# Will this change to a Trainium2 kernel pass its check?

The kernel runs 3 model parts in a row (gemma1b, dsv2, olmo1) on the 8 cores of one Trainium2 chip. It is written with Tile and Bass and kept as a source tree under src/, which a build step joins into one file. The check builds it, runs it in the instruction-level simulator with the race detector on, and compares the outputs with a reference. The source before the change passes.

## The change

~~~diff
--- a/src/gemma1b/out.py
+++ b/src/gemma1b/out.py
@@ -75,7 +75,8 @@
 def _send(k, g, scale, ready):
     k.dve.wait(k.m["x1 gained", g], ready)
     a = tt(k.dve, k.sb[f"h_src{g}"][:], norm_room(k, g)[1], over_tiles(scale, KT), ALU.mult)
-    k.m["hT", g] = k.exchange.gather(k.sb[f"hT{g}"][:], k.sb[f"h_src{g}"][:], "R p k t -> S p R k t", after=[a])
+    before = [k.m["hT", 0]] if g == 1 else []
+    k.m["hT", g] = k.exchange.gather(k.sb[f"hT{g}"][:], k.sb[f"h_src{g}"][:], "R p k t -> S p R k t", after=[a, *before])
     return a
 def second_end(k, g, bank):
     scale = k.sb["n_scale"][:, own(g)]
--- a/src/gemma1b/turn_x.py
+++ b/src/gemma1b/turn_x.py
@@ -1,7 +1,6 @@
 import concourse.bass as bass
 from src.common.kit import ACT, ALU, F32
-from src.common.norms import over_tokens
-from src.common.ops import activate, copy, mm, rsqrt, ts, tt, turn
+from src.common.ops import activate, copy, mm, rsqrt, ts, turn
 from src.gemma1b.config import EPS, KT, OWN
 SHARE = (0, 2, 4, 6, 8)
 TURN = (0, 7, 6)
@@ -22,9 +21,10 @@
     k.pe.wait(k.m["x"][2], k.banks.free[bank])
     for kt in tiles_:
         t = turn(k, k.banks.turn(bank, 128, 128, 128 * (kt - 4 * n)), k.sb["x_tok"][:, 2, bass.ds(kt, 128, step=KT)], k.c["ident"], mark=kt == tiles_[-1])
-    k.dve.wait(t)
-    src = k.banks.turn(bank, 128, 128 * len(tiles_)).rearrange("p (k t) -> p k t", k=len(tiles_))
-    e = tt(k.dve, k.sb["xT"][:, 4 * n : tiles_[-1] + 1, 256:384], src, over_tokens(k.g["g_a"][:, 4 * n : tiles_[-1] + 1], 128), ALU.mult)
+    k.act.wait(t, k.m["g_a"])
+    for kt in tiles_:
+        src, gain = k.banks.turn(bank, 128, 128, 128 * (kt - 4 * n)), k.g["g_a"][:, kt : kt + 1]
+        e = activate(k, k.sb["xT"][:, kt, 256:384], src, ACT.Copy, scale=gain)
     k.banks.free[bank] = e
     k.m.setdefault("xT rest", []).append(e)
 def pick(k):
--- a/src/phases/attention.py
+++ b/src/phases/attention.py
@@ -13,9 +13,9 @@
     inputs.load_tables(k)
     act_tables.use(k, "exp")
     consts.fill(k)
-    inputs.load_own(k)
     inputs.pad(k)
     consts.load_gains(k)
+    inputs.load_own(k)
     consts.load_rotation(k)
     d_inputs.load_small(k)
     consts.load_tables(k)
@@ -29,7 +29,7 @@
     inputs.load_x48(k)
     for k0 in (0, 3, 6):
         inputs.load_up(k, "w_up", 0, k0, k0 + 3)
-    inputs.load_up(k, "w_gate", 1, 0, 5)
+    inputs.load_up(k, "w_gate", 1, 0, 9)
 def turn_and_project_keys(k):
     warm(k, 8, 5)
     consts.first_gain(k)
@@ -50,15 +50,16 @@
         qkv.keys(k, kt)
 def first_queries(k):
     turn_x.token_ew(k, 0, 2)
+    turn_x.own_ew(k, 0, 7)
+    warm(k, 4, 5)
     qkv.scales(k, "k", 0)
     qkv.rotate(k, "k", 0, 0)
-    qkv.project(k, "q", 0)
-    turn_x.own_ew(k, 0, 7)
     qkv.scales(k, "k", 1)
     qkv.rotate(k, "k", 1, 1)
+    qkv.project(k, "q", 0)
+    qkv.scales(k, "q", 0)
+    tables.build_queries(k, 1, 0)
     qkv.turn_rotated(k, "k", 0, 0)
-    tables.build_queries(k, 1, 0)
-    qkv.scales(k, "q", 0)
     qkv.turn_rotated(k, "k", 1, 1)
     qkv.rotate(k, "q", 0, 0)
     turn_x.token_squares(k, 2)
@@ -67,51 +68,48 @@
     qkv.project(k, "v", 0)
     qkv.turn_rotated(k, "q", 0, 0)
     qkv.values(k, 0)
+    turn_x.turn_rest(k, 1, 4)
     attend.scores(k, 0, 2)
+    attend.softmax(k, 0, 2)
     qkv.project(k, "v", 1)
-    turn_x.turn_rest(k, 1, 6)
-    turn_x.turn_rest(k, 2, 4)
+    turn_x.turn_rest(k, 2, 6)
     qkv.values(k, 1)
-    attend.softmax(k, 0, 2)
     turn_x.token_ew(k, 2, 3)
     qkv.project(k, "k", 2)
     attend.turn_probs(k, 0, 5)
     qkv.scales(k, "k", 2)
     attend.mix(k, 0, 7)
-    qkv.rotate(k, "k", 2, 1)
+    qkv.project(k, "q", 1)
     out.partial(k, 0, ((0, 0, 3, False), (2, 3, 2, True), (3, 5, 2, False), (5, 7, 2, True)))
 def second_queries(k):
+    qkv.rotate(k, "k", 2, 1)
     turn_x.own_ew(k, 1, 7)
-    qkv.project(k, "q", 1)
     tables.build_queries(k, 1, 1)
-    qkv.turn_rotated(k, "k", 2, 1)
     qkv.scales(k, "q", 1)
     qkv.rotate(k, "q", 1, 0)
+    qkv.project(k, "v", 2)
+    qkv.turn_rotated(k, "k", 2, 1)
+    qkv.values(k, 2)
     consts.turn_gains(k, 5)
-    turn_x.own_x(k, 0)
-    qkv.project(k, "v", 2)
-    qkv.turn_rotated(k, "q", 1, 0)
-    attend.scores(k, 1, 3)
-    qkv.values(k, 2)
-    attend.softmax(k, 1, 3)
+    turn_x.own_x(k, 2)
 def residual(k):
     out.over_heads(k, 0, 0)
-    out.first_norm(k, 0, 6)
+    out.first_norm(k, 0, 3)
     out.second_start(k, 0)
-    attend.turn_probs(k, 1, 4)
+    qkv.turn_rotated(k, "q", 1, 0)
     out.second_squares(k, 0)
     out.second_start(k, 1)
     out.second_end(k, 0, 7)
-    attend.mix(k, 1, 5)
     out.second_squares(k, 1)
-    out.second_end(k, 1, 6)
-    out.partial(k, 1, ((2, 0, 5, False), (3, 5, 4, True)))
+    attend.scores(k, 1, 3)
+    out.second_end(k, 1, 5)
+    attend.softmax(k, 1, 3)
 def gemma1b_attention(k):
     first_loads(k)
     turn_and_project_keys(k)
     first_queries(k)
-    inputs.load_up(k, "w_gate", 1, 5, 9, k.m["w parts", 0].ready)
-    inputs.load_up(k, "w_up", 1, 0, 9)
+    inputs.load_up(k, "w_up", 1, 0, 9, k.m["w parts", 0].ready)
+    d_inputs.load_kv(k)
     second_queries(k)
     residual(k)
     act_tables.use(k, "gelu")
--- a/src/phases/mlp.py
+++ b/src/phases/mlp.py
@@ -1,13 +1,12 @@
 from src.common import act_tables
 from src.dsv2 import fold
 from src.dsv2 import inputs as d_inputs
-from src.gemma1b import finish, inputs, mlp, out
+from src.gemma1b import attend, finish, inputs, mlp, out
 UP = ((0, 2), (1, 3))
 def stream_for_dsv2(k):
-    d_inputs.load_kv(k, [k.m["hT", 0], k.m["kr", "q", 1], k.m["xo"]])
-    inputs.load_down(k, 0, 3)
+    inputs.load_down(k, 0, 3, k.m["hT", 1].ready)
     inputs.load_down(k, 3, 7)
-    d_inputs.load_tiles(k, "w_q", 0, 16)
+    d_inputs.load_tiles(k, "w_q", 0, 16, [k.m["head scale", "q", 1], k.m["xo"]])
     d_inputs.load_tiles(k, "w_lift", 0, 4)
     d_inputs.load_tiles(k, "w_o", 0, 16)
 def gemma1b_down(k, g, banks=(0, 1, 2)):
@@ -15,11 +14,12 @@
         mlp.down_part(k, g, c, banks[c], c == 1)
 def last_group(k, n):
     return {
-        1: [lambda: fold.turn_tables(k, 7)],
-        4: [lambda: out.late_residual(k, 0, 4, 5)],
-        6: [lambda: out.late_residual(k, 1, 4, 5)],
-        7: [lambda: out.late_residual(k, 2, 4, 5)],
-        8: [lambda: out.late_residual(k, 3, 4, 5)],
+        0: [lambda: attend.turn_probs(k, 1, 4), lambda: attend.mix(k, 1, 5)],
+        1: [lambda: out.partial(k, 1, ((6, 0, 5, False), (7, 5, 4, True))), lambda: fold.turn_tables(k, 4)],
+        9: [lambda: out.late_residual(k, 0, 4, 5)],
+        11: [lambda: out.late_residual(k, 1, 4, 5)],
+        12: [lambda: out.late_residual(k, 2, 4, 5)],
+        13: [lambda: out.late_residual(k, 3, 4, 5)],
     }.get(n, [])
 def gemma1b_mlp(k):
     up = lambda g, j: mlp.up_tile(k, g, j, UP[j % 2])
@@ -28,7 +28,7 @@
         up(g, j)
         for step in last_group(k, n):
             step()
-        for i in {7: (0,), 8: (1, 2), 9: (3, 4), 10: (5,), 11: (6,), 12: (7,), 13: (8,)}.get(n, ()):
+        for i in {2: (0,), 3: (1,), 4: (2, 3), 5: (4, 5), 6: (6,), 7: (7,), 8: (8,)}.get(n, ()):
             fold.fold_tile(k, "wkv", i)
     act_tables.use(k, "exp")
     d_inputs.pad(k, [k.m["x1", 2], k.m["y_attn", 1]])
~~~

## Review

The diff reorders steps in src/phases/attention.py and moves the fixed-bank calls around. In the old file, from its first line: which steps name which bank, and what stands between them?

~~~text
$ cat -n src/phases/attention.py | sed -n '1,80p'
1	from src.common import act_tables, consts
2	from src.common.warm import warm
3	from src.dsv2 import inputs as d_inputs
4	from src.gemma1b import attend, inputs, out, qkv, tables, turn_x
5	def first_loads(k):
6	    k.read_core_index()
7	    consts.load_ident(k)
8	    inputs.load_x(k, 0)
9	    consts.load_gain(k)
10	    inputs.load_x(k, 1)
11	    inputs.load_head_gains(k)
12	    inputs.load_keys(k)
13	    inputs.load_tables(k)
14	    act_tables.use(k, "exp")
15	    consts.fill(k)
16	    inputs.load_own(k)
17	    inputs.pad(k)
18	    consts.load_gains(k)
19	    consts.load_rotation(k)
20	    d_inputs.load_small(k)
21	    consts.load_tables(k)
22	    k.exchange.prime()
23	    inputs.load_qkv(k, "w_q", k.m["x"][1])
24	    inputs.load_qkv(k, "w_v")
25	    inputs.load_last_x(k)
26	    inputs.load_out(k)
27	    for k0 in (0, 3, 6):
28	        inputs.load_up(k, "w_gate", 0, k0, k0 + 3)
29	    inputs.load_x48(k)
30	    for k0 in (0, 3, 6):
31	        inputs.load_up(k, "w_up", 0, k0, k0 + 3)
32	    inputs.load_up(k, "w_gate", 1, 0, 5)
33	def turn_and_project_keys(k):
34	    warm(k, 8, 5)
35	    consts.first_gain(k)
36	    turn_x.pick(k)
37	    turn_x.token_squares(k, 0)
38	    for kt in range(9):
39	        turn_x.turn_tile(k, kt)
40	        if kt > 2:
41	            qkv.keys(k, kt - 3)
42	        if kt == 2:
43	            turn_x.token_squares(k, 1)
44	            warm(k, 4, 5)
45	        if kt == 4:
46	            tables.spread_gains(k, 1)
47	        if kt > 4:
48	            tables.build_keys(k, 1, kt - 5)
49	    for kt in range(6, 9):
50	        qkv.keys(k, kt)
51	def first_queries(k):
52	    turn_x.token_ew(k, 0, 2)
53	    qkv.scales(k, "k", 0)
54	    qkv.rotate(k, "k", 0, 0)
55	    qkv.project(k, "q", 0)
56	    turn_x.own_ew(k, 0, 7)
57	    qkv.scales(k, "k", 1)
58	    qkv.rotate(k, "k", 1, 1)
59	    qkv.turn_rotated(k, "k", 0, 0)
60	    tables.build_queries(k, 1, 0)
61	    qkv.scales(k, "q", 0)
62	    qkv.turn_rotated(k, "k", 1, 1)
63	    qkv.rotate(k, "q", 0, 0)
64	    turn_x.token_squares(k, 2)
65	    turn_x.token_scales(k, 0, 3)
66	    turn_x.turn_rest(k, 0, 6)
67	    qkv.project(k, "v", 0)
68	    qkv.turn_rotated(k, "q", 0, 0)
69	    qkv.values(k, 0)
70	    attend.scores(k, 0, 2)
71	    qkv.project(k, "v", 1)
72	    turn_x.turn_rest(k, 1, 6)
73	    turn_x.turn_rest(k, 2, 4)
74	    qkv.values(k, 1)
75	    attend.softmax(k, 0, 2)
76	    turn_x.token_ew(k, 2, 3)
77	    qkv.project(k, "k", 2)
78	    attend.turn_probs(k, 0, 5)
79	    qkv.scales(k, "k", 2)
80	    attend.mix(k, 0, 7)
~~~

The old order of steps up to line 80 is printed: qkv.project takes no bank argument, and scales, rotate and values follow it. The new order puts rotate k 2 after project q 1, and warm(k, 4, 5) after own_ew 0 and before scales k 0. From the qkv calls: which banks do project, scales and rotate use, and what do they wait on?

~~~text
$ cat -n src/gemma1b/qkv.py | sed -n '1,80p'
1	import concourse.bass as bass
2	from src.common.kit import ACT, ALU, F32
3	from src.common.ops import activate, copy, mm, rsqrt, stt, tt, turn
4	from src.gemma1b.config import KT
5	BANK = {("k", 0): 2, ("k", 1): 3, ("k", 2): 4, ("q", 0): 5, ("q", 1): 6, ("v", 0): 7, ("v", 1): 0, ("v", 2): 1}
6	def _mm(k, what, i, kt):
7	    w, n = k.sb[f"w_{what}"][:, kt, :], _rows(what, i)
8	    if what == "q":
9	        x = k.sb["xT"][:, kt, bass.ds(k.pe_parity + 256 * i, n, step=2)]
10	    else:
11	        x = k.sb["xT"][:, kt, 128 * i : 128 * i + 128]
12	    return mm(k, k.banks.acc(BANK[what, i], n, 256), x, w, kt == 0, kt == KT - 1, mark=kt == KT - 1)
13	def keys(k, kt):
14	    k.pe.wait(k.m["xT"][kt], k.m["w_k"], [k.banks.free[BANK["k", i]] for i in range(2)])
15	    for i in range(2):
16	        k.m["proj", "k", i] = _mm(k, "k", i, kt)
17	def project(k, what, i):
18	    late = i == 2 or (what, i) == ("q", 1)
19	    k.pe.wait(k.m["xT rest" if late else "xT"], k.m[f"w_{what}"], k.banks.free[BANK[what, i]])
20	    for kt in range(KT):
21	        k.m["proj", what, i] = _mm(k, what, i, kt)
22	def values(k, i):
23	    bank = BANK["v", i]
24	    k.act.wait(k.m["proj", "v", i], k.m["r", i])
25	    e = activate(k, k.sb["v"][:, i, :], k.banks.acc(bank, 128, 256), ACT.Copy, scale=k.sb["x_r"][:, i : i + 1])
26	    k.banks.free[bank] = e
27	    k.m.setdefault("v", []).append(e)
28	def _rows(what, i):
29	    return 64 if (what, i) == ("q", 1) else 128
30	def _scale(k, what, i):
31	    n, at = _rows(what, i), i + 3 * (what == "q")
32	    return k.sb["h_ssq"][0:n, at : at + 1], k.sb["h_rr"][0:n, at : at + 1]
33	def scales(k, what, i):
34	    sb, n = k.sb, _rows(what, i)
35	    if "h_ssq" not in sb.tensors:
36	        sb.tiny("h_ssq", [128, 5], F32), sb.tiny("h_rr", [128, 5], F32)
37	    src, (ssq, rr) = k.banks.acc(BANK[what, i], n, 256), _scale(k, what, i)
38	    k.act.wait(k.m["proj", what, i], k.m.get("junk"))
39	    a = k.m["junk"] = activate(k, sb["junk"][0:n, 0, 0:256], src, ACT.Square, accum=ssq)
40	    ew, ew_ready = (sb["x_ew"], k.m["ew", i]) if what == "k" else (sb["q_ew"], k.m["q ew", i])
41	    k.act.wait(a, ew_ready)
42	    k.m["head scale", what, i] = rsqrt(k, rr, rr, ssq, 1.0 / 256, ew[0:n, i : i + 1])
43	def rotate(k, what, i, slot):
44	    sb, dve, pool, n = k.sb, k.dve, k.pool, _rows(what, i)
45	    src, (_, rr) = k.banks.acc(BANK[what, i], n, 256), _scale(k, what, i)
46	    dve.wait(k.m["head scale", what, i], k.m["table", what] if what == "k" else k.m["table", what, i], k.m.get(("t free", slot)))
47	    c, s = "c" + what, "s" + what
48	    t1, t2, kr = sb["t1"][0:n, slot, :], sb["t2"][0:n, slot, :], sb["kr"][0:n, slot, :]
49	    stt(dve, t1, src, rr, sb[c][0:n, i, :], ALU.mult, ALU.mult)
50	    a = stt(dve, t2, src, rr, sb[s][0:n, i, :], ALU.mult, ALU.mult)
51	    k.banks.free[BANK[what, i]] = a
52	    pool.wait(a, k.m.get(("kr free", slot)))
53	    tt(pool, kr[:, 0:128], t1[:, 0:128], t2[:, 128:256], ALU.subtract)
54	    k.m["t free", slot] = k.m["kr", what, i] = tt(pool, kr[:, 128:256], t1[:, 128:256], t2[:, 0:128], ALU.add)
55	def turn_rotated(k, what, i, slot):
56	    sb, n, bank = k.sb, _rows(what, i), BANK[what, i]
57	    k.pe.wait(k.m["kr", what, i], k.banks.free[bank])
58	    for half in (0, 1):
59	        t = turn(k, k.banks.turn(bank, 128, n, n * half), sb["kr"][0:n, slot, 128 * half : 128 * half + 128], k.c["ident"][0:n, 0:n], mark=half == 1)
60	    k.m["kr free", slot] = t
61	    k.dve.wait(t)
62	    e = copy(k.dve, sb[f"{what}T"][:, :, 128 * i : 128 * i + n], k.banks.turn(bank, 128, 2 * n).rearrange("p (h t) -> p h t", h=2))
63	    k.banks.free[bank] = e
64	    k.m.setdefault(f"{what}T", []).append(e)
~~~

Projections hold fixed banks: k2 in 4, q1 in 6, v2 in 1, and q scales need the "q ew" mark plus junk. The diff also replaces the DVE evacuation in turn_rest by an ACT one. From that hunk: what do turn_rest, own_ew, own_x and the ew marks wait on in src/gemma1b/turn_x.py?

~~~text
$ cat -n src/gemma1b/turn_x.py | sed -n '1,80p'
1	import concourse.bass as bass
2	from src.common.kit import ACT, ALU, F32
3	from src.common.norms import over_tokens
4	from src.common.ops import activate, copy, mm, rsqrt, ts, tt, turn
5	from src.gemma1b.config import EPS, KT, OWN
6	SHARE = (0, 2, 4, 6, 8)
7	TURN = (0, 7, 6)
8	def turn_tile(k, kt):
9	    b = TURN[kt % 3]
10	    k.pe.wait(k.m["ident"], k.banks.free[b])
11	    for i in range(2):
12	        k.pe.wait(k.m["x"][i])
13	        t = turn(k, k.banks.turn(b, 128, 128, 128 * i), k.sb["x_tok"][:, i, bass.ds(kt, 128, step=KT)], k.c["ident"], mark=i == 1)
14	    out, src, gain = k.sb["xT"][:, kt, 0:256], k.banks.turn(b, 128, 256), k.g["g_a"][:, kt : kt + 1]
15	    lane = k.dve if kt in SHARE else k.act
16	    lane.wait(t, k.m["g_a"])
17	    e = ts(k.dve, out, src, gain, ALU.mult) if kt in SHARE else activate(k, out, src, ACT.Copy, scale=gain)
18	    k.banks.free[b] = e
19	    k.m.setdefault("xT", []).append(e)
20	def turn_rest(k, n, bank):
21	    tiles_ = range(4 * n, min(4 * n + 4, KT))
22	    k.pe.wait(k.m["x"][2], k.banks.free[bank])
23	    for kt in tiles_:
24	        t = turn(k, k.banks.turn(bank, 128, 128, 128 * (kt - 4 * n)), k.sb["x_tok"][:, 2, bass.ds(kt, 128, step=KT)], k.c["ident"], mark=kt == tiles_[-1])
25	    k.dve.wait(t)
26	    src = k.banks.turn(bank, 128, 128 * len(tiles_)).rearrange("p (k t) -> p k t", k=len(tiles_))
27	    e = tt(k.dve, k.sb["xT"][:, 4 * n : tiles_[-1] + 1, 256:384], src, over_tokens(k.g["g_a"][:, 4 * n : tiles_[-1] + 1], 128), ALU.mult)
28	    k.banks.free[bank] = e
29	    k.m.setdefault("xT rest", []).append(e)
30	def pick(k):
31	    k.m["pick"] = copy(k.dve, k.sb.tiny("pick", [128, 64], F32)[:], k.c["ident"][:, bass.ds(k.dve_pid % 2, 64, step=2)])
32	def token_squares(k, i):
33	    sb = k.sb
34	    if i == 0:
35	        sb.tiny("x_ssq", [128, 3], F32)
36	    k.act.wait(k.m["x"][i])
37	    k.m["x_ssq", i] = activate(k, sb["junk"][:, i, :], sb["x_tok"][:, i, :], ACT.Square, accum=sb["x_ssq"][:, i : i + 1])
38	def token_ew(k, i0, i1):
39	    sb, c = k.sb, slice(i0, i1)
40	    if i0 == 0:
41	        for n in ("x_w", "x_r", "x_ew"):
42	            sb.tiny(n, [128, 3], F32)
43	    k.dve.wait([k.m["x_ssq", i] for i in range(i0, i1)])
44	    a = ts(k.dve, sb["x_w"][:, c], sb["x_ssq"][:, c], 1.0 / 1152, ALU.mult, EPS, ALU.add)
45	    k.dve.wait(a)
46	    b = ts(k.dve, sb["x_ew"][:, c], sb["x_w"][:, c], EPS, ALU.mult)
47	    for i in range(i0, i1):
48	        k.m["ew", i] = b
49	def token_scales(k, i0, i1):
50	    sb, r = k.sb, k.sb["x_r"][:, i0:i1]
51	    k.act.wait([k.m["x_ssq", i] for i in range(i0, i1)], k.m["eps"])
52	    e = rsqrt(k, r, r, sb["x_ssq"][:, i0:i1], 1.0 / 1152, sb["eps"][:])
53	    for i in range(i0, i1):
54	        k.m["r", i] = e
55	def own_ew(k, i, bank):
56	    sb, n = k.sb, 64 * (2 - i)
57	    if i == 0:
58	        sb.tiny("q_ew", [128, 2], F32)
59	    out = k.banks.acc(bank, n, 1)
60	    for part, j in enumerate((0, 1) if i == 0 else (2,)):
61	        k.pe.wait(k.m["ew", j], k.m["pick"], k.banks.free[bank])
62	        t = mm(k, out[64 * part : 64 * part + 64, :], sb["pick"][:], sb["x_ew"][:, j : j + 1], True, True, mark=True)
63	    k.dve.wait(t)
64	    k.m["q ew", i] = k.banks.free[bank] = copy(k.dve, sb["q_ew"][0:n, i : i + 1], out)
65	def own_x(k, bank):
66	    k.pe.wait(k.m["x48"], k.banks.free[bank])
67	    for kt in range(KT):
68	        t = turn(k, k.banks.turn(bank, 128, OWN, OWN * kt), k.sb["x48"][:, 128 * kt : 128 * kt + 128], k.c["ident"][0:48, 0:48], mark=kt == KT - 1)
69	    k.dve.wait(t)
70	    k.m["xo"] = k.banks.free[bank] = copy(k.dve, k.sb["xo"][:], k.banks.turn(bank, 128, 432).rearrange("p (k t) -> p k t", k=KT))
~~~

The diff passes bank numbers and warm(k, 4, 5) at a new place, while the printed qkv table gives bank 4 to k 2 and 5 to q 0. Where is the free mark of each bank set?

~~~text
$ grep -rnE 'banks\.free|def (warm|acc|turn|activate|copy|over_tokens)\b|["'"'"']g_a["'"'"']|"xT rest"' src
src/olmo1/project.py:19:    k.m["o_c"] = k.banks.free[bank] = tt(k.dve, sb["o_c"][:], y, over_tiles(mean, 16), ALU.subtract)
src/olmo1/project.py:25:    k.pe.wait(k.m["o_cg"], k.m["o_w", i], k.banks.free[bank] if i == 0 else None)
src/olmo1/project.py:34:    k.m["o_scale"] = k.banks.free[bank] = rsqrt(k, scale[:], scale[:], var, 1.0, sb["eps"][:])
src/olmo1/project.py:40:    k.m["o_vT"] = k.banks.free[qkv_bank] = tt(dve, sb["o_vT"][:].rearrange("p (h b) -> p h b", h=2), qkv[:, 4:6, :], over_tiles(sb["o_scale"][:], 2), ALU.mult)
src/olmo1/project.py:41:    k.pe.wait(a, k.m["o_rot"], k.banks.free[bank])
src/olmo1/project.py:47:    k.m["o_qxk"] = k.banks.free[bank] = tt(dve, sb["o_qxk"][:], sb["o_q"][:], rot[:, 96:192], ALU.mult)
src/olmo1/attend.py:5:    k.pe.wait(k.m["o_q"], k.m["o_kT"], k.banks.free[bank] if first == 0 else None)
src/olmo1/attend.py:11:    a = k.banks.free[s_bank] = copy(k.dve, sb["o_s"][:], k.banks.acc(s_bank, 128, PAIRS))
src/olmo1/attend.py:12:    k.pe.wait(k.m["o_qxk"], k.m["ones_f"], k.banks.free[new_bank])
src/olmo1/attend.py:14:    k.pe.wait(a, k.m["ident_f"], k.banks.free[bank])
src/olmo1/attend.py:29:    k.banks.free[bank] = k.banks.free[new_bank] = a
src/olmo1/attend.py:39:    k.pe.wait(k.m["o_p"], k.banks.free[bank])
src/olmo1/attend.py:42:    k.m["o_pT"] = k.banks.free[bank] = copy(k.dve, sb["o_pT"][:], k.banks.turn(bank, 128, PAIRS))
src/olmo1/attend.py:43:    k.pe.wait(k.m["o_w_new"], k.banks.free[new_bank])
src/olmo1/attend.py:47:    k.m["o_new v"] = k.banks.free[new_bank] = tt(k.dve, sb["o_qxk"][:], sb["o_vT"][:], w, ALU.mult)
src/olmo1/attend.py:50:    k.pe.wait(k.m["o_pT"], k.m["o_v"], k.banks.free[bank] if first == 0 else None)
src/olmo1/attend.py:56:        a = k.banks.free[bank] = tt(k.dve, sb["o_q"][:], out, sb["o_qxk"][:], ALU.add)
src/olmo1/out.py:5:    k.pe.wait(k.m["o_mix"], k.m["o_wo"], k.banks.free[bank])
src/olmo1/out.py:11:    k.m["y2b"] = k.banks.free[bank] = tt(k.dve, y2[:], out, sb["y1b"][:, :, 0:48], ALU.add)
src/olmo1/out.py:14:    k.pe.wait(k.m["y2b"], k.banks.free[bank])
src/olmo1/out.py:18:    a = k.banks.free[bank] = copy(k.dve, tok[:], k.banks.turn(bank, 48, 256))
src/olmo1/keys.py:5:    k.pe.wait(k.m["keys", chunk], k.banks.free[bank])
src/olmo1/keys.py:13:    e = k.banks.free[bank] = act_copy(k, out, src) if on_act else copy(k.dve, out, src)
src/gemma1b/tables.py:4:    k.pe.wait(k.m["g_n"], k.m["ones"], k.banks.free[bank])
src/gemma1b/tables.py:13:    k.banks.free[bank] = e
src/gemma1b/mlp.py:7:        pe.wait(k.m["hT", g], k.m[w, int(j > 3)], k.m["pad"], k.banks.free[bank])
src/gemma1b/mlp.py:13:            a = k.banks.free[bank] = activate(k, sb["act1"][0:size, slot, :], k.banks.acc(bank, size, 128), ACT.Gelu_apprx_tanh)
src/gemma1b/mlp.py:16:    k.banks.free[banks[1]] = k.m["act1 free", slot] = k.m["hid", g, j] = e
src/gemma1b/mlp.py:20:        k.pe.wait(k.m["hT", g], k.banks.free[bank])
src/gemma1b/mlp.py:25:        k.m["late", g] = k.banks.free[bank] = copy(k.dve, out[0:size, j, :], k.banks.acc(bank, size, 128))
src/gemma1b/mlp.py:42:    pe.wait(k.m["w_down"], k.banks.free[bank])
src/gemma1b/mlp.py:51:    e = k.banks.free[bank] = act_copy(k, out, y) if on_act else copy(k.dve, out, y)
src/gemma1b/mlp.py:58:    k.pe.wait(k.m["y", g], k.banks.free[bank])
src/gemma1b/turn_x.py:10:    k.pe.wait(k.m["ident"], k.banks.free[b])
src/gemma1b/turn_x.py:14:    out, src, gain = k.sb["xT"][:, kt, 0:256], k.banks.turn(b, 128, 256), k.g["g_a"][:, kt : kt + 1]
src/gemma1b/turn_x.py:16:    lane.wait(t, k.m["g_a"])
src/gemma1b/turn_x.py:18:    k.banks.free[b] = e
src/gemma1b/turn_x.py:22:    k.pe.wait(k.m["x"][2], k.banks.free[bank])
src/gemma1b/turn_x.py:27:    e = tt(k.dve, k.sb["xT"][:, 4 * n : tiles_[-1] + 1, 256:384], src, over_tokens(k.g["g_a"][:, 4 * n : tiles_[-1] + 1], 128), ALU.mult)
src/gemma1b/turn_x.py:28:    k.banks.free[bank] = e
(118 lines in all)
~~~

The ACT form of turn_rest would wait on the turn and g_a, and its mark is e of the last tile; own_ew and own_x wait on and refresh the bank's free mark. The diff also chains the two gathers and moves out.partial and first_norm to other banks. What do the functions of src/gemma1b/out.py wait on?

~~~text
$ cat -n src/gemma1b/out.py | sed -n '1,80p'
1	from src.common.kit import ALU, F32
2	from src.common.norms import over_tiles, over_tokens, pooled_end, pooled_start, squares, token_scale
3	from src.common.ops import act_copy, copy, mm, tt
4	from src.gemma1b.attend import ROWS
5	from src.gemma1b.config import D, EACH, KT, OWN
6	def partial(k, a, places):
7	    sb, n, src = k.sb, ROWS[a], k.sb[f"w_src{a}"]
8	    k.pe.wait(k.m["mixT", a], k.m["w_o"])
9	    parts = []
10	    for bank, m0, count, on_act in places:
11	        k.pe.wait(k.banks.free[bank])
12	        for m in range(m0, m0 + count):
13	            for half in (0, 1):
14	                t = mm(k, k.banks.acc(bank, 128, n, n * (m - m0)), sb["w_o"][:, half, 128 * m : 128 * m + 128], sb["mixT"][:, half, 128 * a : 128 * a + n],
15	                       half == 0, half == 1, mark=half == 1)
16	        lane = k.act if on_act else k.dve
17	        lane.wait(t)
18	        out = src[:, :, m0 : m0 + count, :].rearrange("p s m t -> p m s t")
19	        y = k.banks.acc(bank, 128, n * count).rearrange("p (m s t) -> p m s t", m=count, s=8)
20	        e = k.banks.free[bank] = act_copy(k, out, y) if on_act else copy(k.dve, out, y)
21	        parts.append(e)
22	    flat = lambda name: sb[f"{name}{a}"][:].rearrange("p s m t -> p s (m t)")
23	    k.m["w parts", a] = k.exchange.scatter(flat("w_dst"), flat("w_src"), "R p S f -> S p R f", after=parts)
24	def over_heads(k, a, bank):
25	    k.pe.wait(k.m["w parts", a], k.banks.free[bank])
26	    n = KT * ROWS[a] // 8
27	    for r in (0, 1):
28	        for h in range(4):
29	            src = k.sb[f"w_dst{a}"][:, 2 * h + r].rearrange("p m t -> p (m t)")
30	            t = mm(k, k.banks.acc(bank, 128, n, n * r), k.c["ident"], src, h == 0, h == 3, mark=h == 3)
31	    k.m["y_attn", a] = t
32	def own(g):
33	    return slice(EACH * g, EACH * g + EACH)
34	def norm_room(k, g):
35	    return k.sb["nsq"][:, :, own(g)], k.sb["yg"][:, :, own(g)]
36	def norm_start(k, g, y, ready, gain):
37	    sq, yg = norm_room(k, g)
38	    a = k.m["norm sq", g] = squares(k, y, ready, sq)
39	    k.dve.wait(a, k.m["gains"])
40	    k.m["norm gained", g] = tt(k.dve, yg, y, over_tokens(gain, EACH), ALU.mult)
41	    return k.m["norm gained", g]
42	def norm_end(k, g, bank):
43	    (sq, yg), scale = norm_room(k, g), k.sb["n_scale"][:, own(g)]
44	    c = token_scale(k, sq, k.m["norm sq", g], scale, D, bank)
45	    k.dve.wait(k.m["norm gained", g], c)
46	    return tt(k.dve, yg, yg, over_tiles(scale, KT), ALU.mult)
47	def _natural(x, count):
48	    return x.rearrange("p k (g t r) -> p g k t r", g=count, r=2)
49	def _gain_first(k, a, y_bank):
50	    sb, first, count = k.sb, 2 * a, 2 - a
51	    cols = slice(EACH * first, EACH * (first + count))
52	    y = k.banks.acc(y_bank, 128, 2 * KT * 8 * count).rearrange("p (r k g t) -> p g k t r", r=2, k=KT, g=count)
53	    sq = [squares(k, y[:, i], k.m["y_attn", a], _natural(sb["nsq"][:, :, cols], count)[:, i]) for i in range(count)]
54	    gain = k.g["g_a2"].unsqueeze(2).unsqueeze(3).to_broadcast([128, KT, EACH // 2, 2])
55	    k.dve.wait(sq, k.m["gains"])
56	    for i in range(count):
57	        out = _natural(sb["yg"][:, :, cols], count)[:, i]
58	        k.m["norm gained", first + i] = k.banks.free[y_bank] = tt(k.dve, out, y[:, i], gain, ALU.mult)
59	    return sq, cols
60	def first_norm(k, y_bank, bank):
61	    sq, cols = _gain_first(k, 0, y_bank)
62	    scale = k.sb.tiny("n_scale", [128, OWN], F32)[:, cols]
63	    k.m["scale1"] = token_scale(k, k.sb["nsq"][:, :, cols], sq, scale, D, bank)
64	def second_start(k, g, scale=None, ready=None):
65	    sb, t, (_, yg) = k.sb, own(g), norm_room(k, g)
66	    k.dve.wait(k.m["norm gained", g], ready or k.m["scale1"])
67	    a = tt(k.dve, yg, yg, over_tiles(sb["n_scale"][:, t] if scale is None else scale, KT), ALU.mult)
68	    k.dve.wait(a, k.m["xo"])
69	    b = k.m["x1", g] = tt(k.dve, sb["x1"][:, :, t], yg, sb["xo"][:, :, t], ALU.add)
70	    k.dve.wait(b)
71	    k.m["x1 gained", g] = tt(k.dve, yg, sb["x1"][:, :, t], over_tokens(k.g["g_m"], EACH), ALU.mult)
72	    return a
73	def second_squares(k, g):
74	    k.m["x1 sq", g] = squares(k, k.sb["x1"][:, :, own(g)], k.m["x1", g], norm_room(k, g)[0])
75	def _send(k, g, scale, ready):
76	    k.dve.wait(k.m["x1 gained", g], ready)
77	    a = tt(k.dve, k.sb[f"h_src{g}"][:], norm_room(k, g)[1], over_tiles(scale, KT), ALU.mult)
78	    k.m["hT", g] = k.exchange.gather(k.sb[f"hT{g}"][:], k.sb[f"h_src{g}"][:], "R p k t -> S p R k t", after=[a])
79	    return a
80	def second_end(k, g, bank):
~~~

The diff of src/phases/attention.py calls warm, whose body is still unread. From the warm call in the diff: what does src/common/warm.py hold?

~~~text
$ grep -rnE . src/common/warm.py
1:from src.common.ops import mm
2:def warm(k, n, bank):
3:    k.pe.wait(k.m["ones"], k.banks.free[bank])
4:    ones = k.sb["ones"][:]
5:    for _ in range(n):
6:        t = mm(k, k.banks.acc(bank, 128, 512), ones, ones.unsqueeze(1).to_broadcast([128, 4, 128]), True, True, mark=_ == n - 1)
7:    k.banks.free[bank] = t
~~~

The new order moves scores and softmax of group 1 into residual, and turn_probs, mix and partial of group 1 into the MLP phase. From those calls in the diff: what does src/gemma1b/attend.py hold, bank by bank and wait by wait?

~~~text
$ grep -rnE . src/gemma1b/attend.py
1:from src.common.ops import act_copy, copy, mm, turn
2:from src.common.softmax import row_softmax
3:from src.gemma1b.config import SCALE
4:ROWS = (128, 64)
5:BLOCKS = (2, 3)
6:def scores(k, a, bank):
7:    sb, n, keys = k.sb, ROWS[a], 128 * BLOCKS[a]
8:    k.pe.wait(k.m["kT"][0 : BLOCKS[a]], k.m["qT"][a], k.m["own"], k.banks.free[bank])
9:    s = k.banks.acc(bank, n, keys)
10:    mm(k, s, k.c["ident"][0:n, 0:n], sb["mask"][0:n, a, 0:keys], True, False)
11:    for half in (0, 1):
12:        t = mm(k, s, sb["qT"][:, half, 128 * a : 128 * a + n], sb["kT"][:, half, 0:keys], False, half == 1, mark=half == 1)
13:    k.m["scores", a] = (s, t, sb["prob"][0:n, a, 0:keys], sb["probn"][0:n, a, 0:keys])
14:def softmax(k, a, bank):
15:    (k.m["prob", a],), (k.banks.free[bank],) = row_softmax(k, f"g{a}", [k.m["scores", a]], SCALE)
16:def turn_probs(k, a, bank):
17:    sb, n, blocks = k.sb, ROWS[a], BLOCKS[a]
18:    k.pe.wait(k.m["prob", a], k.banks.free[bank])
19:    for i in range(blocks):
20:        t = turn(k, k.banks.turn(bank, 128, n, n * i), sb["probn"][0:n, a, 128 * i : 128 * i + 128], k.c["ident"][0:n, 0:n], mark=i == blocks - 1)
21:    out, src = sb["probT"][:, 0:blocks, 128 * a : 128 * a + n], k.banks.turn(bank, 128, blocks * n).rearrange("p (i t) -> p i t", i=blocks)
22:    lane = (k.dve, k.act)[a]
23:    lane.wait(t)
24:    k.m["probT", a] = k.banks.free[bank] = copy(lane, out, src) if a == 0 else act_copy(k, out, src)
25:def mix(k, a, bank):
26:    sb, n, blocks = k.sb, ROWS[a], BLOCKS[a]
27:    k.pe.wait(k.m["probT", a], k.m["v"][0:blocks], k.banks.free[bank])
28:    for half in (0, 1):
29:        for i in range(blocks):
30:            t = mm(k, k.banks.acc(bank, 128, n, n * half), sb["v"][:, i, 128 * half : 128 * half + 128],
31:                   sb["probT"][:, i, 128 * a : 128 * a + n], i == 0, i == blocks - 1, mark=i == blocks - 1)
32:    out = sb["mixT"][:, :, 128 * a : 128 * a + n]
33:    if a:
34:        k.act.wait(t)
35:        k.m["mixT", a] = k.banks.free[bank] = act_copy(k, out, k.banks.acc(bank, 128, 2 * n).rearrange("p (h t) -> p h t", h=2))
36:    else:
37:        k.dve.wait(t)
38:        for half in (0, 1):
39:            src = k.banks.acc(bank, 128, n, n * half).rearrange("p (g s t) -> p g s t", g=2, s=8)
40:            k.m["mixT", a] = k.banks.free[bank] = copy(k.dve, out[:, half].rearrange("p (s g t) -> p g s t", s=8, g=2), src)
~~~

The printed bodies of out, warm and attend show the PE steps that write a bank waiting on its free mark. load_kv loses its waits on hT 0, kr q 1 and xo, and w_q gains waits on head scale q 1 and xo. Which tiles do src/dsv2/inputs.py and its loaders use?

~~~text
$ grep -rnE . src/dsv2/inputs.py
1:import concourse.bass as bass
2:from src.common.consts import Batch
3:from src.common.kit import BF
4:from src.common.stream import tiles
5:from src.dsv2.config import FF, HIDDEN, PAD
6:def load_small(k):
7:    batch = Batch(k, k.pool, "dsv2_small")
8:    for name in ("cos", "sin"):
9:        batch.load(k.sb.tiny(f"d_{name}", [128, 2, 32], BF)[:], k.ins[f"dsv2_{name}"].rearrange("(i p) c -> p i c", p=128))
10:    k.m["dsv2_small"] = batch.mark()
11:def load_kv(k, after=()):
12:    kv, raw = tiles(k.ins["dsv2_w_kv"], 0, 16), k.sb["d_wkv_raw"]
13:    k.m["d_wkv_raw"] = [k.stream.load(raw[:, :, 0:128], kv[:, :, bass.ds((k.sp_pid // 2) * 128, 128)], after),
14:                        k.stream.load(raw[:, :, 128:192], kv[:, :, 512:576])]
15:def load_tiles(k, name, k0, k1, after=()):
16:    out = {"w_q": "d_wq_raw", "w_lift": "d_lift", "w_o": "d_wo"}[name]
17:    k.m.setdefault(("loaded", out), []).append(k.stream.load(k.sb[out][:, k0:k1, :], tiles(k.ins[f"dsv2_{name}"], k0, k1), after))
18:def load_up(k, name, k0, k1, after):
19:    out = k.sb[f"d_{name}"][:, FF * k0 : FF * k1].rearrange("p (k c) -> p k c", c=FF)
20:    k.m.setdefault(f"d_{name}", []).append(k.stream.load(out, tiles(k.ins[f"dsv2_w_{name}"], k0, k1), after))
21:def pad(k, after):
22:    k.pool.wait(after)
23:    for name in ("d_gate", "d_up"):
24:        k.m["d_pad"] = k.pool.done(k.nc.gpsimd.memset(k.sb[name][:, 16 * FF : 16 * FF + PAD], 0.0))
25:def zero_down(k):
26:    for rows in (slice(32, 64), slice(64, 128)):
27:        k.pool.wait(k.pool.last)
28:        k.m["d_down zeros"] = k.pool.done(k.nc.gpsimd.memset(k.sb["d_down"][rows, 5, :], 0.0))
29:def load_down(k, hidden, after):
30:    for j in hidden:
31:        rows = 128 if j < 5 else HIDDEN[5][1]
32:        src = k.ins["dsv2_w_down"][128 * j : 128 * j + rows, :]
33:        k.m.setdefault("d_down", []).append(k.stream.load(k.sb["d_down"][0:rows, j, :], src, [after, k.m["folded"], k.m["d_down zeros"]]))
~~~

The diff loads all nine w_gate tiles of part 1 early without a wait, and w_up part 1 behind the ready marks of w parts 0; the first load_down now waits on the ready marks of hT 1. What does load_up in src/gemma1b/inputs.py take as slot and wait?

~~~text
$ grep -rnE . src/gemma1b/inputs.py
1:import numpy as np
2:import concourse.bass as bass
3:from src.common.consts import NEVER, Batch, inline
4:from src.common.stream import tiles
5:from src.gemma1b.config import FF, GROUPS, HIDDEN, KT, PAD, PARTS, WINDOW
6:def masks():
7:    out = []
8:    for p in (0, 1):
9:        gap = np.arange(p, 384, 2)[:, None] - np.arange(384)[None, :]
10:        out.append(np.where((gap >= 0) & (gap < WINDOW), 0.0, NEVER))
11:    return np.stack(out, axis=1)
12:def load_x(k, *tiles_):
13:    x = k.ins["gemma1b_x"].rearrange("(i p) d -> p i d", p=128)
14:    for i in tiles_:
15:        batch = Batch(k, k.act, f"x{i}")
16:        batch.load(k.sb["x_tok"][:, i, :], x[:, i, :])
17:        k.m.setdefault("x", []).append(batch.mark())
18:def load_last_x(k):
19:    k.m["x"].append(k.stream.load(k.sb["x_tok"][:, 2, :], k.ins["gemma1b_x"][256:384, :]))
20:def _by_row(k, name):
21:    return k.sb[name][:], k.ins[f"gemma1b_{name}"].rearrange("(p k) c -> p k c", k=KT)
22:def load_keys(k):
23:    batch = Batch(k, k.act, "w_k")
24:    batch.load(*_by_row(k, "w_k"))
25:    k.m["w_k"] = batch.mark()
26:def load_qkv(k, name, after=()):
27:    k.m[name] = k.stream.load(*_by_row(k, name), after)
28:def load_tables(k):
29:    batch = Batch(k, k.act, "cos")
30:    for name in ("cos", "sin"):
31:        batch.load(k.sb[name][:], k.ins[f"gemma1b_{name}"].rearrange("(i p) d -> p i d", p=128))
32:    k.m["cos"] = batch.mark()
33:def load_x48(k):
34:    x, x48 = k.ins["gemma1b_x"], k.sb["x48"]
35:    k.m["x48"] = [k.stream.load(x48[16 * g : 16 * g + 16, :], x[bass.ds(k.sp_pid * 16 + 128 * g, 16), :]) for g in range(GROUPS)]
36:def load_out(k):
37:    k.m["w_o"] = k.stream.load(k.sb["w_o"][:], tiles(k.ins["gemma1b_w_o"], 0, 2))
38:def load_up(k, name, part, k0, k1, after=()):
39:    c0, c1 = PARTS[part]
40:    out = k.sb[name][:, FF * k0 : FF * k1].rearrange("p (k c) -> p k c", c=FF)[:, :, c0:c1]
(65 lines in all)
~~~

A wait removed from a load can matter where its tile shares bytes with another. From the tile names in the diff and the printed files (kr, x_tok, x48, xT): where are the offsets of those tiles and of the weights placed?

~~~text
$ grep -rnE '["'"'"'](x_tok|x48|wkv|w_kv|kr|w_src0|w_up1?|w_gate1?|w_down|xT|junk|w_q|t1)["'"'"'].*[0-9]|\.(place|put|tile|at|alias)\(|def (tiny|tile|place|alias|load_[a-z]+)\b' src
src/olmo1/inputs.py:3:def load_keys(k, chunk, after):
src/olmo1/inputs.py:6:def load_projection(k, i, k0, k1, after):
src/olmo1/inputs.py:9:def load_values(k, part, after):
src/olmo1/inputs.py:13:def load_wo(k, after):
src/olmo1/plan.py:2:def place(k):
src/main.py:19:    gemma_plan.place(k)
src/main.py:20:    dsv2_plan.place(k)
src/main.py:21:    olmo1_plan.place(k)
src/gemma1b/inputs.py:12:def load_x(k, *tiles_):
src/gemma1b/inputs.py:19:    k.m["x"].append(k.stream.load(k.sb["x_tok"][:, 2, :], k.ins["gemma1b_x"][256:384, :]))
src/gemma1b/inputs.py:22:def load_keys(k):
src/gemma1b/inputs.py:26:def load_qkv(k, name, after=()):
src/gemma1b/inputs.py:28:def load_tables(k):
src/gemma1b/inputs.py:35:    k.m["x48"] = [k.stream.load(x48[16 * g : 16 * g + 16, :], x[bass.ds(k.sp_pid * 16 + 128 * g, 16), :]) for g in range(GROUPS)]
src/gemma1b/inputs.py:36:def load_out(k):
src/gemma1b/inputs.py:38:def load_up(k, name, part, k0, k1, after=()):
src/gemma1b/inputs.py:42:def load_down(k, k0, k1, after=()):
src/gemma1b/inputs.py:45:        k.m.setdefault("w_down", []).append(k.stream.load(k.sb["w_down"][:, k0:full, :], tiles(down, k0, full), after))
src/gemma1b/inputs.py:47:        k.m.setdefault("w_down", []).append(k.stream.load(k.sb["w_down"][0:n, 6, :], down[768:864, :], after))
src/gemma1b/inputs.py:56:def load_own(k):
src/gemma1b/mlp.py:19:    for w, bank, out in (("w_gate", banks[0], sb["gate2"]), ("w_up", banks[1], sb[f"hid{g}"])):
src/gemma1b/mlp.py:46:            t = mm(k, k.banks.acc(bank, 128, 128, 128 * (m - 3 * c)), sb["w_down"][0:size, j, 128 * m : 128 * m + 128], sb[f"hid{g}"][0:size, j, :],
src/gemma1b/turn_x.py:13:        t = turn(k, k.banks.turn(b, 128, 128, 128 * i), k.sb["x_tok"][:, i, bass.ds(kt, 128, step=KT)], k.c["ident"], mark=i == 1)
src/gemma1b/turn_x.py:14:    out, src, gain = k.sb["xT"][:, kt, 0:256], k.banks.turn(b, 128, 256), k.g["g_a"][:, kt : kt + 1]
src/gemma1b/turn_x.py:24:        t = turn(k, k.banks.turn(bank, 128, 128, 128 * (kt - 4 * n)), k.sb["x_tok"][:, 2, bass.ds(kt, 128, step=KT)], k.c["ident"], mark=kt == tiles_[-1])
src/gemma1b/turn_x.py:27:    e = tt(k.dve, k.sb["xT"][:, 4 * n : tiles_[-1] + 1, 256:384], src, over_tokens(k.g["g_a"][:, 4 * n : tiles_[-1] + 1], 128), ALU.mult)
src/gemma1b/turn_x.py:37:    k.m["x_ssq", i] = activate(k, sb["junk"][:, i, :], sb["x_tok"][:, i, :], ACT.Square, accum=sb["x_ssq"][:, i : i + 1])
src/gemma1b/turn_x.py:68:        t = turn(k, k.banks.turn(bank, 128, OWN, OWN * kt), k.sb["x48"][:, 128 * kt : 128 * kt + 128], k.c["ident"][0:48, 0:48], mark=kt == KT - 1)
src/gemma1b/plan.py:4:def place(k):
src/gemma1b/plan.py:6:    row("A", 0, ("x_tok", [128, 3, 1152], BF), ("xT", [128, 9, 384], BF), ("w_k", [128, 9, 256], BF), ("w_v", [128, 9, 256], BF),
src/gemma1b/plan.py:7:        ("w_q", [128, 9, 256], BF), ("w_o", [128, 2, 1152], BF),
src/gemma1b/plan.py:9:    row("B", 0, ("w_gate", [128, KT * FF + PAD], BF), ("w_up", [128, KT * FF + PAD], BF), ("w_down", [128, 7, 1152], BF))
src/gemma1b/plan.py:10:    row("C", 22656, ("junk", [128, 3, 1152], BF), ("x48", [48, 1152], BF))
src/gemma1b/plan.py:13:             ("kT", [128, 2, 384], BF), ("qT", [128, 2, 192], BF), ("v", [128, 3, 256], BF), ("t1", [128, 2, 256], F32),
src/gemma1b/plan.py:14:             ("t2", [128, 2, 256], F32), ("kr", [128, 2, 256], BF), ("prob", [128, 2, 384], F32), ("probn", [128, 2, 384], BF),
src/gemma1b/qkv.py:9:        x = k.sb["xT"][:, kt, bass.ds(k.pe_parity + 256 * i, n, step=2)]
src/gemma1b/qkv.py:11:        x = k.sb["xT"][:, kt, 128 * i : 128 * i + 128]
src/gemma1b/qkv.py:14:    k.pe.wait(k.m["xT"][kt], k.m["w_k"], [k.banks.free[BANK["k", i]] for i in range(2)])
src/gemma1b/qkv.py:39:    a = k.m["junk"] = activate(k, sb["junk"][0:n, 0, 0:256], src, ACT.Square, accum=ssq)
src/gemma1b/qkv.py:48:    t1, t2, kr = sb["t1"][0:n, slot, :], sb["t2"][0:n, slot, :], sb["kr"][0:n, slot, :]
(68 lines in all)
~~~

load_kv fills d_wkv_raw, and w_q, w_lift and w_o fill d_wq_raw, d_lift and d_wo; src/gemma1b/plan.py places rows with start offsets, with x_tok first in row A and junk at 22656 in row C. Which bytes do the Gemma tiles take?

~~~text
$ grep -rnE '\brow\(|\(f?"[A-Za-z0-9_{}]+", \[[0-9]+,.*(BF|F32)\)|def row|^(FF|KT|PAD|OWN|EACH|HIDDEN|PARTS|SHARD)\b.* = |^FF|^[A-Z, ]+= .*1152' src
src/olmo1/project.py:6:    temp = sb.tiny("o_rot_t", [128, 128], F32)
src/olmo1/project.py:10:    k.m["o_rot"] = stt(dve, sb.tiny("o_rot", [128, 128], BF)[:], k.c["swap128"], k.g["sin"], temp[:], ALU.mult, ALU.add)
src/olmo1/project.py:12:    k.m["ones_f"] = k.pool.done(k.nc.gpsimd.memset(sb.tiny("ones_f", [128, 1], F32)[:], 1.0))
src/olmo1/project.py:31:    scale = sb.tiny("o_scale", [128, 48], F32)
src/olmo1/plan.py:4:    row("B", 0, ("o_kT", [128, 96, 128], BF), ("o_w", [128, 16, 768], BF))
src/olmo1/plan.py:5:    row("C", 0, ("o_keys", [128, 4, 16, 128], BF))
src/olmo1/plan.py:6:    at = row("C", 0, ("o_v0", [128, 64, 128], BF), ("y1T", [128, 8, 2, 48], BF), ("o_c", [128, 16, 48], BF), ("o_sq", [128, 16, 48], BF),
src/olmo1/plan.py:7:             ("o_mix", [128, 8, 2, 48], BF))
src/olmo1/plan.py:9:    row("D", 36864, ("o_v1", [128, 16, 128], BF))
src/olmo1/plan.py:10:    at = row("D", 46272, ("o_v2", [128, 16, 128], BF), ("o_wo", [128, 16, 256], BF))
src/olmo1/plan.py:12:    at = row("D", 40960, ("o_e", [96, 128], F32), ("o_p", [96, 128], BF), ("o_pT", [128, 96], BF), ("o_qk", [128, 4, 48], BF),
src/olmo1/plan.py:13:             ("o_vT", [128, 96], F32), ("o_q", [128, 96], BF), ("o_qxk", [128, 96], F32))
src/olmo1/plan.py:15:    row("D", 25600, ("o_cg", [128, 16, 48], BF))
src/olmo1/plan.py:16:    row("D", 31232, ("o_s", [128, 96], F32))
src/olmo1/out.py:9:    y2 = sb.tiny("y2b", [128, 2, 48], BF)
src/olmo1/out.py:12:def rows(k, bank):
src/olmo1/out.py:13:    tok = k.sb.tiny("y2_tok", [48, 256], BF)
src/gemma1b/config.py:1:TOKENS, D, HEAD, FF = 384, 1152, 256, 864
src/gemma1b/config.py:2:KT = 9
src/gemma1b/config.py:3:OWN = 48
src/gemma1b/config.py:7:HIDDEN = [(128 * j, min(128, FF - 128 * j)) for j in range(7)]
src/gemma1b/config.py:8:PAD = 128 * 7 - FF
src/gemma1b/config.py:9:PARTS = ((0, 512), (512, FF))
src/gemma1b/turn_x.py:31:    k.m["pick"] = copy(k.dve, k.sb.tiny("pick", [128, 64], F32)[:], k.c["ident"][:, bass.ds(k.dve_pid % 2, 64, step=2)])
src/gemma1b/turn_x.py:35:        sb.tiny("x_ssq", [128, 3], F32)
src/gemma1b/turn_x.py:58:        sb.tiny("q_ew", [128, 2], F32)
src/gemma1b/plan.py:6:    row("A", 0, ("x_tok", [128, 3, 1152], BF), ("xT", [128, 9, 384], BF), ("w_k", [128, 9, 256], BF), ("w_v", [128, 9, 256], BF),
src/gemma1b/plan.py:7:        ("w_q", [128, 9, 256], BF), ("w_o", [128, 2, 1152], BF),
src/gemma1b/plan.py:8:        *((f"w_{way}{a}", [128, 8, 9, 16 - 8 * a], BF) for way in ("src", "dst") for a in (0, 1)))
src/gemma1b/plan.py:9:    row("B", 0, ("w_gate", [128, KT * FF + PAD], BF), ("w_up", [128, KT * FF + PAD], BF), ("w_down", [128, 7, 1152], BF))
src/gemma1b/plan.py:10:    row("C", 22656, ("junk", [128, 3, 1152], BF), ("x48", [48, 1152], BF))
src/gemma1b/plan.py:11:    at = row("D", 0, ("mask", [128, 2, 384], BF), ("cos", [128, 3, 128], BF), ("sin", [128, 3, 128], BF), ("head_gains", [1, 512], BF),
src/gemma1b/plan.py:12:             ("ck", [128, 3, 256], F32), ("sk", [128, 3, 256], F32), ("cq", [128, 2, 256], F32), ("sq", [128, 2, 256], F32),
src/gemma1b/plan.py:13:             ("kT", [128, 2, 384], BF), ("qT", [128, 2, 192], BF), ("v", [128, 3, 256], BF), ("t1", [128, 2, 256], F32),
src/gemma1b/plan.py:14:             ("t2", [128, 2, 256], F32), ("kr", [128, 2, 256], BF), ("prob", [128, 2, 384], F32), ("probn", [128, 2, 384], BF),
src/gemma1b/plan.py:15:             ("probT", [128, 3, 192], BF))
src/gemma1b/plan.py:16:    at = row("D", at, ("mixT", [128, 2, 192], BF), ("cos_q", [128, 2, 128], BF), ("sin_q", [128, 2, 128], BF))
src/gemma1b/plan.py:18:    at = row("D", 32768, ("xo", [128, KT, OWN], BF), ("x1", [128, KT, OWN], F32), ("nsq", [128, KT, OWN], BF), ("yg", [128, KT, OWN], F32))
src/gemma1b/plan.py:20:        at = row("D", at, (f"h_src{g}", [128, KT, EACH], BF), (f"yr_src{g}", [128, KT + 2, EACH], BF))
src/gemma1b/plan.py:21:    at = row("D", at, ("y0_tok", [16, 1152], BF))
(87 lines in all)
~~~

Row A runs x_tok to w_dst1 from 0, row C starts junk at 22656 (6912 bytes), then x48; row D starts with mask and holds kr, and xo lies at 32768. The d_ tiles did not show. From the dsv2_plan.place call in src/main.py: where does that plan put d_wkv_raw, d_wq_raw, d_lift and d_wo?

~~~text
$ cat -n src/dsv2/plan.py | sed -n '1,60p'
1	from src.common.kit import BF, F32
2	from src.dsv2.config import FF, GROUPS, PAD
3	def place(k):
4	    row = k.sb.row
5	    row("C", 0, ("d_wq", [128, 9, 384], BF), ("d_wkv", [128, 9, 192], BF), ("d_lift", [128, 4, 512], BF), ("d_wo", [128, 16, 256], BF),
6	        ("d_down", [128, 6, 2048], BF))
7	    at = row("C", 24704, ("d_wq_raw", [128, 16, 384], BF), ("d_wkv_raw", [128, 16, 192], BF))
8	    assert at <= k.sb.at["d_down"] + 5 * 4096
9	    row("A", 0, ("d_gate", [128, 16 * FF + PAD], BF), ("d_up", [128, 16 * FF + PAD], BF))
10	    at = row("D", 43712, *((f"yr{h}", [128, 8, 11, 16], BF) for h in (0, 1)),
11	             *((f"kvT{h}", [128, 512], BF) for h in (0, 1)), *((f"kv_src{h}", [128, 64], BF) for h in (0, 1)),
12	             *((f"k_raw{h}", [128, 128], BF) for h in (0, 1)))
13	    at = row("D", at, ("qn", [128, 2, 256], BF), ("q_raw", [128, 256], BF), ("q_rot", [128, 256], BF), ("d_t1", [128, 128], F32),
14	        ("d_t2", [128, 128], F32), ("d_cosT", [128, 256], BF), ("d_sinT", [128, 256], BF), ("d_mix_src", [128, 2, 128], BF),
15	        ("k_rot", [128, 256], BF), ("kn", [128, 2, 256], BF), ("fold", [128, 384], F32))
16	    assert k.sb.at["fold"] == 58304 and at <= 60096
17	    row("D", 60096, ("x2", [128, 2, 256], F32))
18	    row("D", 0, ("lat_sq0", [128, 4, 128], BF), ("lat_r0", [128, 128], F32), ("d_prob0", [128, 2, 128], F32), ("d_probn0", [128, 2, 128], BF),
19	        ("d_probT0", [128, 2, 128], BF), ("d_v", [128, 2, 256], BF), ("d_mix0", [128, 8, 2, 128], BF))
20	    row("D", 8704, ("lat_sq1", [128, 4, 128], BF), ("lat_r1", [128, 128], F32), ("d_probn1", [128, 2, 256], BF), ("d_probT1", [128, 2, 256], BF))
21	    row("D", 13312, ("d_mix1", [128, 8, 2, 128], BF))
22	    row("D", 17408, ("xg1", [128, 8, 258], BF), ("d_prob1", [128, 2, 256], F32))
23	    row("D", 27136, ("xg0", [128, 8, 258], BF), ("xg_src", [128, 2, 258], BF))
24	    row("D", 12288, ("x2_sq", [128, 2, 256], BF))
25	    row("D", 0, ("r2", [128, 256], F32), ("d_a", [128, 6, 128], BF))
26	    row("D", 3584, ("y1_tok", [128, 2, 256], BF), *((f"d_hid{g}", [128, 6, n], BF) for g, (_, n) in enumerate(GROUPS)), ("y1b", [128, 2, 256], BF))
27	    row("D", 8704, *((f"d_y_src{g}", [128, 8, 2, n], BF) for g, (_, n) in enumerate(GROUPS)))
28	    for g, place_ in enumerate((58560, 43712, 32768)):
29	        row("D", place_, (f"d_y_dst{g}", [128, 8, 2, GROUPS[g][1]], BF))
~~~

src/dsv2/plan.py puts d_wq_raw at 24704 to 36992 and d_wkv_raw at 36992 to 43136 in row C; junk with x48 ends at 22656 + 6912 + 2304 = 31872. The load without waits therefore misses both. The places of hT, hid and act1 were not shown and stay open. What does the check report on the changed kernel?

## Verdict

1. The change reorders group 1 attention, evacuates turn_rest on ACT, reassigns PSUM banks and lifts waits from loads.
2. Banks: k 2 sits in 4, q 1 in 6 and v 2 in 1 (qkv.py:5). Between project and rotate or values, the steps that were read use other banks: turn_probs 5, mix 7, partial 0, 2, 3, 5, own_ew 7, turn_rotated k 2 again 4 after its rotate. warm fills bank 5 before project q 0, which waits on its mark (warm.py:7, qkv.py:19).
3. Slots: rotate k 2 in slot 1 waits on kr free of k 1; rotate q 1 in slot 0 waits on that of q 0 (qkv.py:46, 52, 60).
4. turn_rest on ACT waits on the turn and g_a; the last mark feeds xT rest, read by projections k 2, q 1 and v 2.
5. d_wkv_raw begins at 36992, past x48, which ends at 31872, so its lost waits guard no bytes of junk or x48. d_wq_raw at 24704 overlaps both, and head scale q 1 and xo cover the last accesses that were seen.
6. The gather chain adds a wait from hT 1 to hT 0; no cycle was seen.
7. Open: the row offsets of hT, hid and act1 against mask, ck, probn and mixT, which now live longer. This weighs most; likely they are apart. The fold and exchange bodies were not read either.

Forecast: passes.

## The check

~~~text
tile_stack_gemma1b_dsv2_olmo1.py: 47 modules, 1828 lines
Relative error of output 0 in the simulator: 5.175e-03
Relative error of output 1 in the simulator: 6.809e-03
Relative error of output 2 in the simulator: 7.753e-03
1 passed
~~~

## What the pass rests on

The check passed with relative errors 5.175e-03, 6.809e-03 and 7.753e-03; it did not show the places of hT, hid and act1, which stay open. The moved evacuation in turn_rest now rests on the ACT wait for the PE turns. Without it, does any other order still keep ACT behind the PE?

In turn_rest the PE turns the third token block into a PSUM bank, and ACT now copies it tile by tile into xT columns 256 to 384. The ACT wait on t, the mark of the last turn, is the order between the PE writes and the ACT reads that these lines show. Without it ACT can likely read bank 6 or 4 before the turns have landed; the wait on g_a concerns another tile. The kernel should then be stopped on an unordered PE write and ACT read of that bank.

~~~diff
--- a/src/gemma1b/turn_x.py
+++ b/src/gemma1b/turn_x.py
@@ -21,7 +21,7 @@
     k.pe.wait(k.m["x"][2], k.banks.free[bank])
     for kt in tiles_:
         t = turn(k, k.banks.turn(bank, 128, 128, 128 * (kt - 4 * n)), k.sb["x_tok"][:, 2, bass.ds(kt, 128, step=KT)], k.c["ident"], mark=kt == tiles_[-1])
-    k.act.wait(t, k.m["g_a"])
+    k.act.wait(k.m["g_a"])
     for kt in tiles_:
         src, gain = k.banks.turn(bank, 128, 128, 128 * (kt - 4 * n)), k.g["g_a"][:, kt : kt + 1]
         e = activate(k, k.sb["xT"][:, kt, 256:384], src, ACT.Copy, scale=gain)
~~~

The check should fail with a data race: RaceCondition from the race detector between a PE transpose into the PSUM bank of turn_rest and the ACT activation that reads it, likely at turn_x.py in turn_rest.

~~~text
tile_stack_gemma1b_dsv2_olmo1.py: 47 modules, 1828 lines
E   concourse.bass_interp.WorkerFailure: Worker process crashed during simulation: 1 (exit code 1), 2 (exit code 1), 3 (exit code 1), 4 (exit code 1), 5 (exit code 1), 6 (exit code 1), 7 (exit code 1), 8 (exit code 1)
E   Worker 1 raised RuntimeError: Attempt to read data for psum tensor bank6 (id: 7) accessed memory that's uninitialized [len(self.mem_ids) = 8]
E   caused by RuntimeError: in instruction I-520: OpDebugInfo(OpDebugInfoData { op_name: None, tensorizer_id: None, filename: Some("tile_stack_gemma1b_dsv2_olmo1.py"), lineno: Some(287), bass_funcname: Some("common_ops__activate"), kernel_name: Some("test_tile_stack_gemma1b_dsv2_olmo1:timed_kernel"), 
E   (The other workers' errors are in this exception's `raised`, and on stderr.)
1 failed
~~~

## Why

The changed kernel passed. In turn_rest of src/gemma1b/turn_x.py, PE turns the third token block into a PSUM bank, and ACT now waits on t, the mark of the last turn, before it reads that bank into xT. With t alone taken out of that wait, the check failed: worker 1 reported an uninitialized read of bank6 in common_ops__activate. That run bears out this wait only; the runs do not isolate the bank reuse, the gather chain or the load_kv call without waits.

The forecast of the try slipped at the kind of failure: it named RaceCondition, but the printed error is the uninitialized read.

In turn_rest, the engine that reads the bank, DVE before the change and ACT after, waits on the mark of the last turn; without that wait on ACT, the check failed.

Read before the verdict: src/phases/attention.py:1-80, src/gemma1b/qkv.py:1-80, src/gemma1b/turn_x.py:1-80, src/gemma1b/out.py:1-80, src/dsv2/plan.py:1-60.
